# Will this change to a Trainium2 kernel pass its check?

The kernel runs 3 model parts in a row (tinystar, lstm, stablelm) on the 8 cores of one Trainium2 chip. It is written with Tile and Bass and kept as a source tree under src/, which a build step joins into one file. The check builds it, runs it in the instruction-level simulator with the race detector on, and compares the outputs with a reference. The source before the change passes.

## The change

~~~diff
--- a/src/common/order.py
+++ b/src/common/order.py
@@ -28,6 +28,7 @@
 class Section:
     def __init__(self, lanes, name):
         self.lanes, self.name, self.keys, self.credits, self.arrivals = lanes, name, {}, {}, {}
+        self.ends, self.hands = {}, []
         self.pe, self.act, self.dve, self.pool, self.sp = lanes.pe, lanes.act, lanes.dve, lanes.pool, lanes.sp
     def _all(self):
         return [self.pe, self.act, self.dve, self.pool, self.sp, *self.lanes.dmas]
@@ -37,8 +38,10 @@
         self.guard = self.lanes.tc.tile_critical(name=self.name, done=self.keys)
         self.guard.__enter__()
         return self
-    def done(self, lane, *tensors, at=None):
-        self.keys.setdefault((lane.sem, lane.n if at is None else at), []).extend(t[:] for t in tensors)
+    def done(self, lane, *tensors):
+        self.ends.setdefault(lane, {}).update((t.name, t) for t in tensors)
+    def hand(self, lane, *tensors, skip=0):
+        self.hands.append((lane, lane.n + skip, tensors))
     def give(self, what, lane, n=None):
         self.credits.setdefault(what, []).append((lane, lane.n if n is None else n))
     def claim(self, lane, *what):
@@ -55,8 +58,10 @@
         return n
     def __exit__(self, *args):
         if args[0] is None:
+            for lane, n, tensors in self.hands:
+                self.keys.setdefault((lane.sem, min(n, lane.n)), []).extend(t[:] for t in tensors)
             for lane in self._all():
                 if lane.n:
-                    self.keys.setdefault((lane.sem, lane.n), [])
+                    self.keys.setdefault((lane.sem, lane.n), []).extend(t[:] for t in self.ends.get(lane, {}).values())
         return self.guard.__exit__(*args)
 
--- a/src/common/stream.py
+++ b/src/common/stream.py
@@ -9,7 +9,7 @@
     def __init__(self, tensors):
         self.tensors, self.put, self.got = tensors, 0, 0
     def free(self, s, *tensors):
-        s.done(s.pe, *tensors)
+        s.hand(s.pe, *tensors)
         for t in tensors:
             s.give(t.name, s.pe)
     def load(self, view):
@@ -37,7 +37,7 @@
             s.claim(s.sp, *load.names)
             for out, in_ in load.copies:
                 s.load(lane, out, in_)
-            s.done(lane, load.tensor)
+            s.hand(lane, load.tensor)
             s.arrivals.setdefault(load.tensor.name, []).append((lane, lane.n))
             self.sent += 1
 
--- a/src/lstm/cell.py
+++ b/src/lstm/cell.py
@@ -23,7 +23,8 @@
                              skip_group_check=True)
         last = nc.tensor.matmul(out, lhsT=p.b_in[:, q * P:(q + 1) * P], rhs=c.ones[:, 0:len(steps) * SEQS], start=False, stop=False,
                                 skip_group_check=True)
-    s.done(s.pe, p.w_in, p.b_in, p.xs[i], c.ones, arena.pairs[i % 2], at=s.pe.mark(last))
+    s.pe.mark(last)
+    s.done(s.pe, p.w_in, p.b_in, p.xs[i], c.ones, arena.pairs[i % 2])
 def back(s, arena, p, i, t, state):
     nc, gates = s.lanes.nc, gates_of(arena, i)
     for q in (IN, FORGET, OUT, CELL):
@@ -33,8 +34,8 @@
                                     stop=k == KT - 1, skip_group_check=True)
             if q == IN and k == 0:
                 first = s.pe.mark(last)
-    s.done(s.pe, p.w_back, arena.pairs[i % 2], at=s.pe.mark(last))
-    return first, s.pe.n
+    s.done(s.pe, p.w_back, arena.pairs[i % 2])
+    return first, s.pe.mark(last)
 def advance(s, arena, p, i, t, ready):
     nc, gates = s.lanes.nc, gates_of(arena, i)
     view = gates.rearrange("p (q n) -> p q n", n=PITCH)[:, :, t * SEQS:(t + 1) * SEQS]
@@ -43,6 +44,7 @@
     sig = s.act.mark(nc.scalar.activation(p.gate[:, 0:3, :], view[:, 0:3, :], Act.Sigmoid))
     tan = s.act.mark(nc.scalar.activation(p.gate[:, CELL, :], view[:, CELL, :], Act.Tanh))
     s.give(("gates", i % 2), s.act, tan)
+    s.hand(s.act, arena.pairs[i % 2])
     s.dve.wait(s.act, sig)
     s.dve.mark(nc.vector.tensor_tensor(p.prod[:, 1, :], p.gate[:, FORGET, :], old[:], Alu.mult))
     s.dve.wait(s.act, tan)
@@ -52,8 +54,8 @@
     s.act.wait(s.dve, n)
     n = s.act.mark(nc.scalar.activation(p.prod[:, 0, :], new[:], Act.Tanh))
     s.dve.wait(s.act, n)
-    s.done(s.act, p.prod, new)
+    s.hand(s.act, p.gate, p.prod, new)
     s.dve.mark(nc.vector.tensor_tensor(p.send[t][:], p.gate[:, OUT, :], p.prod[:, 0, :], Alu.mult))
-    s.done(s.dve, p.gate, p.prod, p.send[t], *p.cell)
-    s.done(s.act, p.gate, arena.pairs[i % 2])
+    s.hand(s.dve, p.send[t])
+    s.hand(s.dve, p.gate, p.prod, *p.cell, skip=1)
 
--- a/src/lstm/plan.py
+++ b/src/lstm/plan.py
@@ -21,8 +21,9 @@
         self.w_own = const.take("ls_w_own", [P, KT, P], BF16)
         self.b_in = const.take("ls_b_in", [1, 4 * P], BF16)
         self.b_own = const.take("ls_b_own", [P, 1], F32)
-        self.w_in = arena.region("ring").take("ls_w_in", [P, KT, 4 * P], BF16)
-        self.w_back = arena.region("ring", skip=9 * 1024).take("ls_w_back", [P, KT, 4 * P], BF16)
+        raw = arena.region("raw")
+        self.w_in = raw.take("ls_w_in", [P, KT, 4 * P], BF16)
+        self.w_back = raw.take("ls_w_back", [P, KT, 4 * P], BF16)
         self.h0 = [arena.region("ring", skip=(8 + 9 * i) * 1024).take(f"ls_h0{i}", [SEQS, HID // 2], BF16) for i in range(2)]
         late = arena.region("ring", skip=62 * 1024)
         self.c0 = late.take("ls_c0", [SEQS, P], BF16)
--- a/src/lstm/project.py
+++ b/src/lstm/project.py
@@ -23,7 +23,8 @@
     s.give(bank, s.act, s.act.mark(nc.scalar.copy(p.y1[i][:].rearrange("p t u -> p (t u)"), ps)))
     s.done(s.pe, p.w_own, p.state[i], p.yt, c.ident, arena.pairs[bank // 2])
     s.done(s.dve, p.yt, p.b_own, p.xown, arena.pairs[bank // 2])
-    s.done(s.act, p.y1[i], arena.pairs[bank // 2])
+    s.hand(s.act, p.y1[i])
+    s.done(s.act, arena.pairs[bank // 2])
 def first_rows(s, arena, c, p, bank):
     nc = s.lanes.nc
     ps = arena.bank16(bank)[:, 0:P]
@@ -32,5 +33,5 @@
     s.dve.wait(s.pe, n)
     s.give(bank, s.dve, s.dve.mark(nc.vector.tensor_copy(p.first[:], ps)))
     s.done(s.pe, p.yt)
-    s.done(s.dve, p.first)
+    s.hand(s.dve, p.first)
 
--- a/src/schedule.py
+++ b/src/schedule.py
@@ -23,9 +23,9 @@
     w_q, w_k, w_v, w_o = stablelm_load.weights(ins, sl)
     slots = ts.slots.tensors
     w_back, w_in, h0a, h0b, c0, *rest = lstm_load.loads(ins, c, ls)
-    start = [w_v.over(slots[6]), w_in.over(slots[0]), w_back.over(slots[1]), h0a.over(slots[0]), h0b.over(slots[1]), c0.over(slots[6]), *rest]
+    start = [*rest, c0.over(slots[6]), w_v.over(slots[6]), h0a.over(slots[0]), w_q.over(slots[0]), h0b.over(slots[1]), w_k.over(slots[1])]
     wkv, w_q1, w_o1 = second[:3]
-    return [*first, *keys[0], *keys[1], wkv, w_q1, w_o1, *second[3:9], w_q, w_k, *keys[2], *keys[3], *second[9:], *keys[4], *start,
+    return [*first, *keys[0], *keys[1], wkv, w_q1, w_o1, *second[3:9], w_back, w_in, *keys[2], *keys[3], *second[9:], *keys[4], *start,
             *(half for pair in keys[5:] for half in pair), *values, w_o]
 def run(tc, ins, outs):
     nc = tc.nc
--- a/src/stablelm/attend.py
+++ b/src/stablelm/attend.py
@@ -120,5 +120,6 @@
         s.dve.wait(s.pe, n)
         s.dve.mark(nc.vector.tensor_copy(p.mixt[half][:].rearrange("p u b -> p (u b)"), out))
         s.done(s.pe, p.m1, p.stack, p.mixb, self.c.ident, *self.arena.pairs[0:2])
-        s.done(s.dve, p.mix32, p.mixb, p.mixt[half], p.stat, p.qkv, *self.arena.pairs[0:2])
+        s.hand(s.dve, p.mixt[half])
+        s.done(s.dve, p.mix32, p.mixb, p.stat, p.qkv, *self.arena.pairs[0:2])
 
--- a/src/stablelm/plan.py
+++ b/src/stablelm/plan.py
@@ -1,7 +1,7 @@
 from src.common.types import BF16, F32, P
 from src.stablelm.config import BATCH, CHUNK, GROUPS, HALF, HEADS, KT, OWN, PER, ROT, RUN
 KB = 1024
-VALUES = (("ring", 18 * KB), ("ring", 27 * KB), ("ring", 36 * KB), ("ring", 45 * KB), ("raw", 0), ("raw", 8 * KB), ("ring", 54 * KB), ("ring", 0))
+VALUES = (("ring", 18 * KB), ("ring", 27 * KB), ("ring", 36 * KB), ("ring", 45 * KB), ("raw", 0), ("ring", 0), ("ring", 54 * KB), ("raw", 8 * KB))
 class Plan:
     def __init__(self, arena):
         const = arena.region("const", skip=14 * KB + 512)
@@ -13,9 +13,7 @@
         self.stack = const.take("sl_stack", [P, OWN // HEADS], BF16)
         self.place = const.take("sl_place", [P, PER], F32)
         self.quarter = const.take("sl_quarter", [P, GROUPS], F32)
-        raw = arena.region("raw")
-        self.w = [raw.take(f"sl_w{n}", [P, KT, OWN], BF16) for n in "qk"]
-        self.w.append(arena.region("ring", skip=54 * KB).take("sl_wv", [P, KT, OWN], BF16))
+        self.w = [arena.region("ring", skip=skip * KB).take(f"sl_w{n}", [P, KT, OWN], BF16) for n, skip in (("q", 0), ("k", 9), ("v", 54))]
         self.w_o = arena.region("ring", skip=9 * KB).take("sl_w_o", [P, KT, OWN], BF16)
         keys = arena.region("keys")
         self.keys = [keys.take(f"sl_k{i}", [P, CHUNK, RUN], BF16) for i in range(BATCH // CHUNK)]
--- a/src/tinystar/project.py
+++ b/src/tinystar/project.py
@@ -26,7 +26,8 @@
     n = chain(s, out, lambda k: p.wkv[l][:, k, :], p, tiles)
     s.dve.wait(s.pe, n)
     s.dve.mark(s.lanes.nc.vector.tensor_scalar(p.kv[:], out, p.vec[l][:, B_KV:B_KV + 1], None, Alu.add))
-    s.done(s.dve, p.kv, arena.pairs[0])
+    s.hand(s.dve, p.kv)
+    s.done(s.dve, arena.pairs[0])
     s.done(s.pe, p.wkv[l], arena.pairs[0])
 def queries(s, arena, p, l, w, tiles):
     nc = s.lanes.nc
~~~

## Review

The diff drops at= from done, which now takes the lane's count at section exit, and moves a number of other done calls to hand, which stores lane.n plus skip and clamps it when the section exits. This look at src/common/order.py asks how a lane counts its marks, what mark returns, and what the guard receives as keys.

~~~text
$ cat -n src/common/order.py | sed -n '1,64p'
1	class Lane:
2	    def __init__(self, engine, sem):
3	        self.engine, self.sem, self.n, self.seen = engine, sem, 0, {}
4	    def mark(self, inst, by=1):
5	        inst.then_inc(self.sem, by)
6	        self.n += by
7	        return self.n
8	    def wait(self, other, n):
9	        if n > self.seen.get(other, 0):
10	            self.engine.wait_ge(other.sem, n)
11	            self.seen[other] = n
12	    def wait_self(self):
13	        self.wait(self, self.n)
14	class Lanes:
15	    def __init__(self, tc):
16	        nc = tc.nc
17	        self.tc, self.nc = tc, nc
18	        self.pe = Lane(nc.tensor, tc.alloc_semaphore("lane_pe"))
19	        self.act = Lane(nc.scalar, tc.alloc_semaphore("lane_act"))
20	        self.dve = Lane(nc.vector, tc.alloc_semaphore("lane_dve"))
21	        self.pool = Lane(nc.gpsimd, tc.alloc_semaphore("lane_pool"))
22	        self.sp = Lane(nc.sync, None)
23	        self.dmas = []
24	    def dma(self, name):
25	        lane = Lane(None, self.tc.alloc_semaphore(name))
26	        self.dmas.append(lane)
27	        return lane
28	class Section:
29	    def __init__(self, lanes, name):
30	        self.lanes, self.name, self.keys, self.credits, self.arrivals = lanes, name, {}, {}, {}
31	        self.pe, self.act, self.dve, self.pool, self.sp = lanes.pe, lanes.act, lanes.dve, lanes.pool, lanes.sp
32	    def _all(self):
33	        return [self.pe, self.act, self.dve, self.pool, self.sp, *self.lanes.dmas]
34	    def __enter__(self):
35	        for lane in self._all():
36	            lane.n, lane.seen = 0, {}
37	        self.guard = self.lanes.tc.tile_critical(name=self.name, done=self.keys)
38	        self.guard.__enter__()
39	        return self
40	    def done(self, lane, *tensors, at=None):
41	        self.keys.setdefault((lane.sem, lane.n if at is None else at), []).extend(t[:] for t in tensors)
42	    def give(self, what, lane, n=None):
43	        self.credits.setdefault(what, []).append((lane, lane.n if n is None else n))
44	    def claim(self, lane, *what):
45	        for one in what:
46	            for other, n in self.credits.pop(one, ()):
47	                lane.wait(other, n)
48	    def arrived(self, lane, tensor):
49	        for dma, n in self.arrivals.get(tensor.name, ()):
50	            lane.wait(dma, n)
51	    def load(self, lane, out, in_, *tensors, engine=None):
52	        n = lane.mark((engine or self.lanes.nc.sync).dma_start(out=out, in_=in_), 16)
53	        if tensors:
54	            self.done(lane, *tensors)
55	        return n
56	    def __exit__(self, *args):
57	        if args[0] is None:
58	            for lane in self._all():
59	                if lane.n:
60	                    self.keys.setdefault((lane.sem, lane.n), [])
61	        return self.guard.__exit__(*args)
~~~

mark adds to lane.n on each instruction, the old done fixed the count at its call, and at section exit each lane with a nonzero count gets its final count as a key. The diff also moves ls_w_in, ls_w_back, sl_wq, sl_wk and VALUES between ring and raw. This look at src/lstm/plan.py, from its hunk, asks which ring and raw bytes each LSTM tile takes.

~~~text
$ cat -n src/lstm/plan.py | sed -n '1,60p'
1	from src.common.types import BF16, F32, P
2	from src.lstm.config import FT, HID, KT, PER, SEQS, STEPS
3	class Plan:
4	    def __init__(self, arena):
5	        early = arena.region("act", skip=3072)
6	        self.xt = [early.take(f"ls_xt{n}", [P, 8, FT * PER], BF16) for n in range(STEPS)]
7	        act = arena.region("act", skip=12 * 1024)
8	        self.state = [act.take(f"ls_state{i}", [P, 2, KT, SEQS], BF16) for i in range(4)]
9	        self.h0t = act.take("ls_h0t", [P, KT, SEQS], BF16)
10	        self.xs = [act.take(f"ls_xs{i}", [P, 2, FT, SEQS], BF16) for i in range(4)]
11	        self.xown = act.take("ls_xown", [P, STEPS, SEQS], BF16)
12	        self.send = [act.take(f"ls_send{i}", [P, SEQS], BF16) for i in range(2)]
13	        self.cell = [act.take(f"ls_cell{i}", [P, SEQS], F32) for i in range(2)]
14	        self.gate = act.take("ls_gate", [P, 4, SEQS], F32)
15	        self.prod = act.take("ls_prod", [P, 2, SEQS], F32)
16	        self.xsend = act.take("ls_xsend", [P, STEPS, FT, PER], BF16)
17	        self.yt = act.take("ls_yt", [P, 2, SEQS], BF16)
18	        self.y1 = [act.take(f"ls_y1{i}", [SEQS, 2, P], BF16) for i in range(4)]
19	        self.y0 = arena.region("act", skip=46080).take("y0", [P, FT * P], BF16)
20	        const = arena.region("const", skip=11 * 1024)
21	        self.w_own = const.take("ls_w_own", [P, KT, P], BF16)
22	        self.b_in = const.take("ls_b_in", [1, 4 * P], BF16)
23	        self.b_own = const.take("ls_b_own", [P, 1], F32)
24	        self.w_in = arena.region("ring").take("ls_w_in", [P, KT, 4 * P], BF16)
25	        self.w_back = arena.region("ring", skip=9 * 1024).take("ls_w_back", [P, KT, 4 * P], BF16)
26	        self.h0 = [arena.region("ring", skip=(8 + 9 * i) * 1024).take(f"ls_h0{i}", [SEQS, HID // 2], BF16) for i in range(2)]
27	        late = arena.region("ring", skip=62 * 1024)
28	        self.c0 = late.take("ls_c0", [SEQS, P], BF16)
29	        self.b_row = late.take("ls_b_row", [1, P], BF16)
30	        self.first = late.take("ls_first", [P, P], BF16)
~~~

src/lstm/plan.py line 24 to 30 gives w_in at ring 0, w_back at ring 9 KB, the two h0 tiles at 8 KB and 17 KB, and late tiles from 62 KB. From the region names there, this look asks where the regions are defined and which plans place tiles in raw, ring or keys across src/, with the sizes HID, KT, OWN and SEQS.

~~~text
$ grep -rnE 'region\(|"raw"|VALUES|^[A-Z, ]+ = .*[0-9]|self\.slots|slots\.tensors' src
src/outputs.py:4:PARTS = 8
src/tinystar/config.py:1:LAYERS = 2
src/tinystar/config.py:2:TOKENS, D, HEADS, E, FFN = 1024, 768, 12, 64, 3072
src/tinystar/config.py:3:KT = D // 128
src/tinystar/config.py:4:EPS = 1e-5
src/tinystar/config.py:5:SCALE = 0.125
src/tinystar/config.py:6:NEG = -1e30
src/tinystar/config.py:7:JT = 8
src/tinystar/config.py:8:HALF = D // 2
src/tinystar/config.py:9:GROUPS, PER = 3, 4
src/tinystar/config.py:10:ROWS = 32
src/tinystar/config.py:12:VECTORS = 61
src/tinystar/start.py:33:    gap = arena.region("act", skip=36 * 1024).take("gap", [P, 2 * P], F32)
src/tinystar/plan.py:6:        act = arena.region("act")
src/tinystar/plan.py:10:        act = arena.region("act", skip=12 * 1024)
src/tinystar/plan.py:31:        const = arena.region("const", skip=2048)
src/tinystar/plan.py:33:        late = arena.region("act", skip=43904)
src/tinystar/plan.py:40:        ring = arena.region("ring")
src/tinystar/plan.py:41:        self.slots = Slots([ring.take(f"ts_w{i}", [P, 6, D], BF16) for i in range(7)])
src/tinystar/attend.py:4:PASS = (0, 2, 1, 3)
src/schedule.py:17:SENDS = 2 + STEPS + STEPS + 1 + PARTS + STEPS // 2 + 2 + 1
src/schedule.py:24:    slots = ts.slots.tensors
src/common/arena.py:2:KB = 1024
src/common/arena.py:3:SIZES = {F32: 4, BF16: 2, U8: 1}
src/common/arena.py:8:    "raw": (80 * KB + 47616, 16 * KB),
src/common/arena.py:11:END = 160 * KB + 47616
src/common/arena.py:31:    def region(self, name, skip=0):
src/common/stream.py:1:RING = 10
src/common/consts.py:7:        region = arena.region("const")
src/common/consts.py:12:        scratch = arena.region("ring")
src/common/types.py:4:CORES = 8
src/common/types.py:5:P = 128
src/lstm/config.py:1:STEPS, SEQS, HID = 8, 96, 1024
src/lstm/config.py:2:KT = HID // 128
src/lstm/config.py:3:FT = 6
src/lstm/config.py:5:GATES = (0, 1, 3, 2)
src/lstm/config.py:6:IN, FORGET, OUT, CELL = range(4)
src/lstm/config.py:7:PITCH = 256
src/lstm/config.py:8:EARLY = 4
src/lstm/plan.py:5:        early = arena.region("act", skip=3072)
(71 lines in all)
~~~

src/common/arena.py line 8 puts raw at 80 KB plus 47616 with 16 KB, and src/tinystar/plan.py line 41 lays seven slots of 6 times 768 times 2, or 9216, bytes from ring 0; the cut list left other placements unseen. From the diff's schedule hunk, this look asks how src/schedule.py orders loads, sections and the overlay tests that over names.

~~~text
$ cat -n src/schedule.py | sed -n '1,80p'
1	from src.common.arena import Arena
2	from src.common.consts import Consts
3	from src.common.exchange import Exchange
4	from src.common.order import Lanes, Section
5	from src.common.stream import Stream
6	from src.duet import Duet
7	from src.outputs import PARTS, Outputs
8	from src.lstm import load as lstm_load
9	from src.lstm.config import STEPS
10	from src.lstm.plan import Plan as LstmPlan
11	from src.stablelm import load as stablelm_load
12	from src.stablelm.keys import Keys
13	from src.stablelm.plan import Plan as StablelmPlan
14	from src.tinystar import layers as tinystar
15	from src.tinystar import load as tinystar_load
16	from src.tinystar.plan import Plan as TinystarPlan
17	SENDS = 2 + STEPS + STEPS + 1 + PARTS + STEPS // 2 + 2 + 1
18	def all_loads(ins, c, ts, ls, sl):
19	    first, second = tinystar_load.loads(ins, ts, 0), tinystar_load.loads(ins, ts, 1)
20	    halves = stablelm_load.cache(sl.keys, ins["stablelm_k_past"], 2)
21	    keys = [halves[i:i + 2] for i in range(0, len(halves), 2)]
22	    values = stablelm_load.cache(sl.values, ins["stablelm_v_past"], 2)
23	    w_q, w_k, w_v, w_o = stablelm_load.weights(ins, sl)
24	    slots = ts.slots.tensors
25	    w_back, w_in, h0a, h0b, c0, *rest = lstm_load.loads(ins, c, ls)
26	    start = [w_v.over(slots[6]), w_in.over(slots[0]), w_back.over(slots[1]), h0a.over(slots[0]), h0b.over(slots[1]), c0.over(slots[6]), *rest]
27	    wkv, w_q1, w_o1 = second[:3]
28	    return [*first, *keys[0], *keys[1], wkv, w_q1, w_o1, *second[3:9], w_q, w_k, *keys[2], *keys[3], *second[9:], *keys[4], *start,
29	            *(half for pair in keys[5:] for half in pair), *values, w_o]
30	def run(tc, ins, outs):
31	    nc = tc.nc
32	    arena, lanes = Arena(nc), Lanes(tc)
33	    ts, ls, sl = TinystarPlan(arena), LstmPlan(arena), StablelmPlan(arena)
34	    outputs = Outputs(nc, outs)
35	    c = Consts(lanes, arena)
36	    stream = Stream(lanes)
37	    stream.add(all_loads(ins, c, ts, ls, sl))
38	    keys = Keys(lanes, arena, c, sl)
39	    buffers = [*(t[:] for t in (*ts.kvall, *ls.xt, *ls.state, sl.x, *sl.mixall, sl.y2all)), *outputs.buffers()]
40	    vectors = lanes.dma("sl_vectors")
41	    with Exchange(tc, SENDS, buffers) as exchange:
42	        def between():
43	            with Section(lanes, "sl_small") as s:
44	                stablelm_load.small(s, ins, sl, vectors)
45	        def before_last():
46	            with Section(lanes, "sl_columns") as s:
47	                stablelm_load.columns(s, arena, c, sl, 4)
48	        tinystar.run(lanes, arena, c, ts, stream, exchange, ins, between, before_last, keys)
49	        Duet(lanes, arena, c, ls, sl, keys, stream, exchange).run(ts.x, outputs)
50	    nc.sync.dma_start(out=outs[2][:, :], in_=sl.y2all[:].rearrange("b r n -> b (r n)"))
~~~

src/schedule.py lines 26 to 29 show the old w_in and w_back carried over() against slots 0 and 1, while the diff sends both without over, right after second[3:9]. From Stream at line 5 and over, this look at src/common/stream.py asks how copies queue, which DMA lane each load gets, and what claims hold one back.

~~~text
$ cat -n src/common/stream.py | sed -n '1,60p'
1	RING = 10
2	class Load:
3	    def __init__(self, tensor, *copies):
4	        self.tensor, self.copies, self.names = tensor, copies, [tensor.name]
5	    def over(self, *tensors):
6	        self.names += [t.name for t in tensors]
7	        return self
8	class Slots:
9	    def __init__(self, tensors):
10	        self.tensors, self.put, self.got = tensors, 0, 0
11	    def free(self, s, *tensors):
12	        s.done(s.pe, *tensors)
13	        for t in tensors:
14	            s.give(t.name, s.pe)
15	    def load(self, view):
16	        self.put += 1
17	        t = self.tensors[(self.put - 1) % len(self.tensors)]
18	        return Load(t, (t[:], view))
19	    def halves(self, low, high):
20	        load = self.load(low)
21	        half = load.tensor.shape[0] // 2
22	        return Load(load.tensor, (load.tensor[0:half], low), (load.tensor[half:], high))
23	    def take(self):
24	        self.got += 1
25	        return self.tensors[(self.got - 1) % len(self.tensors)]
26	class Stream:
27	    def __init__(self, lanes):
28	        self.lanes = lanes
29	        self.rings = [lanes.dma(f"ring{i}") for i in range(RING)]
30	        self.loads, self.sent = [], 0
31	    def add(self, loads):
32	        self.loads += loads
33	    def pump(self, s, n=1):
34	        for load in self.loads[self.sent:self.sent + n]:
35	            lane = self.rings[self.sent % RING]
36	            s.sp.wait(lane, lane.n)
37	            s.claim(s.sp, *load.names)
38	            for out, in_ in load.copies:
39	                s.load(lane, out, in_)
40	            s.done(lane, load.tensor)
41	            s.arrivals.setdefault(load.tensor.name, []).append((lane, lane.n))
42	            self.sent += 1
~~~

Stream lines 34 to 42: each load waits for its ring lane's count in the section, if that is not zero, then claims only the names it carries, in list order. The hazard: rest now precedes c0.over(slots[6]) and w_v.over(slots[6]), and ls_b_row lies at ring 62 KB plus 256, inside slot 6 (54 to 63 KB). From lstm_load.loads at schedule line 25, this look asks what rest holds.

~~~text
$ cat -n src/lstm/load.py | sed -n '1,50p'
1	import concourse.bass as bass
2	from src.common.stream import Load
3	from src.common.types import P
4	from src.lstm.config import GATES, HID
5	def gate_columns(pid, w, src):
6	    view = src.rearrange("(k p) (g c u) -> p g c k u", p=P, g=4, c=8)
7	    return Load(w, *((w[:, :, q * P:(q + 1) * P], view[:, g, bass.ds(pid, 1), :, :].rearrange("p c k u -> p (c k) u")) for q, g in enumerate(GATES)))
8	def own(pid, view):
9	    return view[:, bass.ds(pid, 1)]
10	def loads(ins, c, p):
11	    bias = ins["lstm_b_in"].rearrange("(o g c u) -> o g c u", o=1, g=4, c=8)
12	    b_in = Load(p.b_in, *((p.b_in[:, q * P:(q + 1) * P], bias[:, g, bass.ds(c.pid, 1), :].rearrange("o c u -> o (c u)")) for q, g in enumerate(GATES)))
13	    c0 = own(c.pid, ins["lstm_c0"].rearrange("b (c u) -> b c u", c=8)).rearrange("b c u -> b (c u)")
14	    b_row = own(c.pid, ins["lstm_b_o"].rearrange("(o c n) -> o c n", o=1, c=8)).rearrange("o c n -> o (c n)")
15	    w_own = own(c.pid, ins["lstm_w_o"].rearrange("(k p) (c u) -> p c k u", p=P, c=8)).rearrange("p c k u -> p (c k) u")
16	    h0 = [Load(t, (t[:], ins["lstm_h0"][:, i * HID // 2:(i + 1) * HID // 2])) for i, t in enumerate(p.h0)]
17	    return [gate_columns(c.pid, p.w_back, ins["lstm_w_back"]), gate_columns(c.pid, p.w_in, ins["lstm_w_in"]), *h0, Load(p.c0, (p.c0[:], c0)),
18	            Load(p.b_row, (p.b_row[:], b_row)), b_in, Load(p.w_own, (p.w_own[:], w_own))]
~~~

Line 18 puts Load(p.b_row) first in rest, with no over, so it claims nothing about slot 6. Whether that bites turns on whether slot 6 is freed in the section that pumps the load. From Stream.pump and Slots.free and take, this look asks where pump, free, take, halves and Section stand in src/, and with which counts.

~~~text
$ grep -rnE 'pump\(|\.free\(|slots\.take|\.take\(\)|halves\(|slots\.load|with Section|region\("raw|\.over\(|RING' src
src/duet.py:12:    def pump(self, n):
src/duet.py:13:        return lambda s: self.stream.pump(s, n)
src/duet.py:43:            (self.pump(1), self.second_drive, self.own_inputs(0), self.by_step(2), self.by_step(3), self.drive(1, low), self.turn(1)),
src/duet.py:44:            (self.pump(1), self.own_inputs(1), self.drive(1, high), self.turn(3)),
src/duet.py:45:            (self.pump(1), self.project(0), self.first_rows, self.by_step(4), self.by_step(5), self.drive(2, low), self.turn(2)),
src/duet.py:46:            (self.pump(1), self.own_inputs(2), self.drive(2, high), self.statistics, self.by_step(6), self.by_step(7), self.turn(3)),
src/duet.py:47:            (self.pump(1), self.own_inputs(3), self.turned, self.drive(3, low), self.turn(2)),
src/duet.py:48:            (self.pump(1), self.drive(3, high), self.qkv(0)),
src/duet.py:49:            (self.pump(1), self.qkv(1), self.project(1), self.turn(1)),
src/duet.py:50:            (self.pump(1), self.qkv(2), self.project(2)),
src/duet.py:64:        with Section(lanes, "wait") as s:
src/duet.py:70:        with Section(lanes, "last_rows") as s:
src/duet.py:71:            self.stream.pump(s, len(self.stream.loads) - self.stream.sent)
src/duet.py:77:        with Section(lanes, "decode") as s:
src/tinystar/start.py:37:    with Section(lanes, "start") as s:
src/tinystar/start.py:39:        stream.pump(s, 2)
src/tinystar/start.py:52:    with Section(lanes, "masks") as s:
src/tinystar/start.py:57:    with Section(lanes, "vectors") as s:
src/tinystar/project.py:47:    p.slots.free(s, w)
src/tinystar/project.py:53:    with Section(lanes, f"project{l}") as s:
src/tinystar/project.py:60:        queries(s, arena, p, l, p.slots.take(), tiles)
src/tinystar/ffn.py:36:                p.slots.free(s, weights[t // 6])
src/tinystar/ffn.py:46:    with Section(lanes, f"out{l}") as s:
src/tinystar/ffn.py:47:        w_o = p.slots.take()
src/tinystar/ffn.py:49:        p.slots.free(s, w_o)
src/tinystar/ffn.py:50:        stream.pump(s, loads[0])
src/tinystar/ffn.py:55:    with Section(lanes, f"ffn{l}") as s:
src/tinystar/ffn.py:60:        ups = [p.slots.take() for _ in range(4)]
src/tinystar/ffn.py:64:        stream.pump(s, loads[1])
src/tinystar/ffn.py:65:        downs = [p.slots.take() for _ in range(4)]
src/tinystar/ffn.py:67:        p.slots.free(s, *downs)
src/tinystar/attend.py:136:    with Section(lanes, f"attend{l}") as s:
src/tinystar/attend.py:140:        stream.pump(s, loads)
src/tinystar/load.py:42:    loads = [p.slots.load(view("tinystar_w_q")), p.slots.halves(w_o[0], w_o[1])]
src/tinystar/load.py:43:    return loads + [p.slots.load(up[:, :, b * D:(b + 1) * D]) for b in range(4)] + [p.slots.load(down[b]) for b in range(4)]
src/tinystar/out.py:9:    with Section(lanes, "round") as s:
src/schedule.py:26:    start = [w_v.over(slots[6]), w_in.over(slots[0]), w_back.over(slots[1]), h0a.over(slots[0]), h0b.over(slots[1]), c0.over(slots[6]), *rest]
src/schedule.py:43:            with Section(lanes, "sl_small") as s:
src/schedule.py:46:            with Section(lanes, "sl_columns") as s:
src/common/stream.py:1:RING = 10
(53 lines in all)
~~~

ffn.py lines 36, 60, 64 and 65 put the up-slot frees, a pump and four down slots in one ffn section; load.py line 43 gives q, o, four ups, four downs per layer. From ffn.py line 64, this look at src/tinystar/ffn.py asks in what order the up slots are read and freed, and what stands before the pump.

~~~text
$ cat -n src/tinystar/ffn.py | sed -n '1,72p'
1	from src.common import norm
2	from src.common.order import Section
3	from src.common.types import P, Act, Alu
4	from src.tinystar.config import B_M, B_UP, D, EPS, FFN, G_M, HALF, KT
5	from src.tinystar.project import normed
6	UP_BANKS = (4, 5, 0, 1, 4, 5)
7	def residual(s, arena, c, p, l, lhs, weights, row, ready):
8	    nc, n = s.lanes.nc, 6 * len(weights)
9	    for h in range(2):
10	        cols, out = slice(h * HALF, (h + 1) * HALF), arena.bank(2 + h)[:, 0:HALF]
11	        for k in range(n):
12	            ready(k)
13	            s.arrived(s.pe, weights[k // 6])
14	            nc.tensor.matmul(out, lhsT=lhs[:, k, :], rhs=weights[k // 6][:, k % 6, cols], start=k == 0, stop=False)
15	        bias = p.rows[l][:, row + cols.start:row + cols.stop]
16	        m = s.pe.mark(nc.tensor.matmul(out, lhsT=c.ones[:, 0:P], rhs=bias, start=False, stop=True))
17	        s.dve.wait(s.pe, m)
18	        s.dve.mark(nc.vector.tensor_tensor(p.x[h][:], p.x[h][:], out, Alu.add))
19	        s.dve.wait_self()
20	        s.dve.mark(nc.vector.bn_stats(p.st[:, h, :], p.x[h][:]))
21	def up(s, arena, p, l, weights, tiles):
22	    nc, groups = s.lanes.nc, []
23	    for g, bank in enumerate(UP_BANKS):
24	        s.claim(s.pe, bank)
25	        if g >= 4:
26	            s.pe.wait(s.act, groups[g - 4])
27	        for i in range(4):
28	            t = 4 * g + i
29	            w = weights[t // 6][:, :, t % 6::6]
30	            for k in range(KT):
31	                s.pe.wait(*tiles[k])
32	                last = nc.tensor.matmul(arena.bank(bank)[:, i * P:(i + 1) * P], lhsT=w[:, k, :], rhs=p.ht[:, k, :], start=k == 0, stop=k == KT - 1)
33	            if i == 3 or t % 6 == 5:
34	                n = s.pe.mark(last)
35	            if t % 6 == 5:
36	                p.slots.free(s, weights[t // 6])
37	        s.act.wait(s.pe, n)
38	        for i in range(4):
39	            t = 4 * g + i
40	            n = s.act.mark(nc.scalar.activation(p.hid[:, t, :], arena.bank(bank)[:, i * P:(i + 1) * P], Act.Gelu_apprx_tanh,
41	                                                bias=p.vec[l][:, B_UP + t:B_UP + t + 1]))
42	        groups.append(n)
43	    return groups
44	def run(lanes, arena, c, p, l, cached, stream, loads):
45	    pairs = arena.pairs
46	    with Section(lanes, f"out{l}") as s:
47	        w_o = p.slots.take()
48	        residual(s, arena, c, p, l, p.mix, [w_o], 0, lambda k: None)
49	        p.slots.free(s, w_o)
50	        stream.pump(s, loads[0])
51	        norm.finish_stats(s, p, EPS)
52	        s.done(s.pe, p.mix, p.rows[l], c.ones, pairs[1])
53	        s.done(s.dve, pairs[1], *p.x)
54	    norm.power(lanes, c, p)
55	    with Section(lanes, f"ffn{l}") as s:
56	        if l:
57	            cached.turn(s, 3, (s.act,))
58	        tiles = normed(s, arena, c, p, l, G_M, B_M)
59	        s.done(s.dve, p.mv, p.xn)
60	        ups = [p.slots.take() for _ in range(4)]
61	        groups = up(s, arena, p, l, ups, tiles)
62	        s.done(s.pe, p.ht, p.xn, pairs[0], pairs[2], pairs[3])
63	        s.done(s.act, p.ht, p.hid, p.vec[l], pairs[0], pairs[2], pairs[3])
64	        stream.pump(s, loads[1])
65	        downs = [p.slots.take() for _ in range(4)]
66	        residual(s, arena, c, p, l, p.hid, downs, D, lambda k: s.pe.wait(s.act, groups[k // 4]))
67	        p.slots.free(s, *downs)
68	        s.done(s.pe, p.hid, p.rows[l], pairs[1], c.ident, c.ones)
69	        norm.finish_stats(s, p, EPS)
70	        s.done(s.dve, p.ht, p.vec[l], pairs[1], pairs[3], *p.x)
~~~

ffn.py lines 35 to 36 free the ups at t of 5, 11, 17 and 23, and line 64 pumps after; normed stands ahead. Slots 5, 6, 0, 1 are layer 1's ups from the load order, so b_row could land while slot 6 is read. From the loads arguments on lines 50 and 64, this look at src/tinystar/layers.py asks for the pump counts.

~~~text
$ cat -n src/tinystar/layers.py | sed -n '1,50p'
1	from src.tinystar import attend, ffn, project, start
2	from src.tinystar.config import E, LAYERS
3	def run(lanes, arena, c, p, stream, exchange, ins, between, before_last, keys):
4	    gap, vectors = start.run(lanes, arena, c, p, stream, ins)
5	    for l in range(LAYERS):
6	        project.run(lanes, arena, c, p, l, keys)
7	        exchange.gather(p.kvall[l][:], p.kv[:])
8	        if l == 0:
9	            start.later(lanes, arena, c, p, ins, gap, vectors)
10	        attend.run(lanes, arena, c, p, l, stream, (7, 12)[l])
11	        if l == 0:
12	            start.second_vectors(lanes, arena, c, p)
13	            lanes.nc.gpsimd.memset(p.qt[E:E + 1, :, :], 0.0)
14	            between()
15	        else:
16	            before_last()
17	        ffn.run(lanes, arena, c, p, l, keys, stream, ((1, 8), (1, 12))[l])
~~~

Pumps are 2, 7, 1, 8, 12, 1, then 12 in ffn1, so which loads share ffn1 depends on the lengths of first, second and each keys pair; whether keys[4] claims anything also matters for b_row. From all_loads, this look asks for each Load constructor, cache, keys placement, remaining at= callers, and where the tiles named by done get a name.

~~~text
$ grep -rnE 'Load\(|def cache|\.over|give\(|"keys"|at=|\.name\b|alloc_|return \[|return loads|pairs = |claim\(s\.sp' src
src/duet.py:20:        return lambda s: s.give(("inputs", n // 2), s.dve, cell.by_step(s, s.dve, self.ls, n // 2, n % 2))
src/outputs.py:11:        return [self.y0[:, :, :], *(t[:, :, :] for t in self.y1)]
src/tinystar/ffn.py:45:    pairs = arena.pairs
src/tinystar/load.py:10:    return Load(p.wkv[l], (p.wkv[l][:, :, 0:E], view("tinystar_w_k")), (p.wkv[l][:, :, E:P], view("tinystar_w_v")))
src/tinystar/load.py:43:    return loads + [p.slots.load(up[:, :, b * D:(b + 1) * D]) for b in range(4)] + [p.slots.load(down[b]) for b in range(4)]
src/tinystar/load.py:45:    return [key_value_weights(ins, p, l), *blocks(ins, p, l)]
src/schedule.py:26:    start = [w_v.over(slots[6]), w_in.over(slots[0]), w_back.over(slots[1]), h0a.over(slots[0]), h0b.over(slots[1]), c0.over(slots[6]), *rest]
src/schedule.py:28:    return [*first, *keys[0], *keys[1], wkv, w_q1, w_o1, *second[3:9], w_q, w_k, *keys[2], *keys[3], *second[9:], *keys[4], *start,
src/common/arena.py:9:    "keys": (96 * KB + 47616, 64 * KB),
src/common/arena.py:14:        self.arena, self.name, self.at, self.end = arena, name, start, start + size
src/common/arena.py:21:        assert self.at <= self.end, f"{name} ends {self.at - self.end} bytes behind region {self.name}"
src/common/arena.py:27:        self.slab = nc.alloc_sbuf_tensor("arena", [P, END + 32], U8)
src/common/arena.py:28:        self.pairs = [nc.alloc_psum_tensor(f"banks{2 * i}{2 * i + 1}", [P, 1024], F32) for i in range(4)]
src/common/arena.py:30:        return self.nc.alloc_sbuf_tensor_at(name, list(shape), dtype, offset=self.base + at)
src/common/stream.py:4:        self.tensor, self.copies, self.names = tensor, copies, [tensor.name]
src/common/stream.py:6:        self.names += [t.name for t in tensors]
src/common/stream.py:14:            s.give(t.name, s.pe)
src/common/stream.py:18:        return Load(t, (t[:], view))
src/common/stream.py:22:        return Load(load.tensor, (load.tensor[0:half], low), (load.tensor[half:], high))
src/common/stream.py:37:            s.claim(s.sp, *load.names)
src/common/stream.py:41:            s.arrivals.setdefault(load.tensor.name, []).append((lane, lane.n))
src/common/order.py:18:        self.pe = Lane(nc.tensor, tc.alloc_semaphore("lane_pe"))
src/common/order.py:19:        self.act = Lane(nc.scalar, tc.alloc_semaphore("lane_act"))
src/common/order.py:20:        self.dve = Lane(nc.vector, tc.alloc_semaphore("lane_dve"))
src/common/order.py:21:        self.pool = Lane(nc.gpsimd, tc.alloc_semaphore("lane_pool"))
src/common/order.py:25:        lane = Lane(None, self.tc.alloc_semaphore(name))
src/common/order.py:30:        self.lanes, self.name, self.keys, self.credits, self.arrivals = lanes, name, {}, {}, {}
src/common/order.py:33:        return [self.pe, self.act, self.dve, self.pool, self.sp, *self.lanes.dmas]
src/common/order.py:37:        self.guard = self.lanes.tc.tile_critical(name=self.name, done=self.keys)
src/common/order.py:40:    def done(self, lane, *tensors, at=None):
src/common/order.py:42:    def give(self, what, lane, n=None):
src/common/order.py:49:        for dma, n in self.arrivals.get(tensor.name, ()):
src/common/exchange.py:16:        inc = self.cc.remote_dma_broadcast_einops(every, mine, remote_sem=sem, repeat=pattern)
src/lstm/project.py:23:    s.give(bank, s.act, s.act.mark(nc.scalar.copy(p.y1[i][:].rearrange("p t u -> p (t u)"), ps)))
src/lstm/project.py:33:    s.give(bank, s.dve, s.dve.mark(nc.vector.tensor_copy(p.first[:], ps)))
src/lstm/cell.py:26:    s.done(s.pe, p.w_in, p.b_in, p.xs[i], c.ones, arena.pairs[i % 2], at=s.pe.mark(last))
src/lstm/cell.py:36:    s.done(s.pe, p.w_back, arena.pairs[i % 2], at=s.pe.mark(last))
src/lstm/cell.py:45:    s.give(("gates", i % 2), s.act, tan)
src/lstm/load.py:7:    return Load(w, *((w[:, :, q * P:(q + 1) * P], view[:, g, bass.ds(pid, 1), :, :].rearrange("p c k u -> p (c k) u")) for q, g in enumerate(GATES)))
src/lstm/load.py:12:    b_in = Load(p.b_in, *((p.b_in[:, q * P:(q + 1) * P], bias[:, g, bass.ds(c.pid, 1), :].rearrange("o c u -> o (c u)")) for q, g in enumerate(GATES)))
(77 lines in all)
~~~

tinystar/load.py line 45 makes first and second 11 loads each, and arena.py line 28 makes pairs from named PSUM tensors; the cut list left cache and the stablelm loads unseen. From stablelm_load in schedule lines 20 to 23, this look at src/stablelm/load.py asks whether a keys pair is two loads and whether any claim before b_row waits on slot 6.

~~~text
$ cat -n src/stablelm/load.py | sed -n '1,45p'
1	import concourse.bass as bass
2	from src.common.stream import Load
3	from src.common.types import P, Alu
4	from src.stablelm.config import BATCH, CHUNK, E, GROUPS, KT, OWN, PER
5	def small(s, ins, p, lane):
6	    for n, name in enumerate(("stablelm_g_a", "stablelm_b_a")):
7	        s.load(lane, p.rows[n * KT:(n + 1) * KT, :], ins[name].rearrange("(r p) -> r p", p=P))
8	    for n, name in enumerate(("stablelm_b_q", "stablelm_b_k", "stablelm_b_v")):
9	        s.load(lane, p.bias[:, n * OWN:(n + 1) * OWN], ins[name].rearrange("(o n) -> o n", o=1))
10	    for n, name in enumerate(("stablelm_cos", "stablelm_cos", "stablelm_sin", "stablelm_sin")):
11	        s.load(lane, p.cs16[:, n, :], ins[name][0:1, :].partition_broadcast(P).rearrange("p o n -> p (o n)"))
12	    s.done(lane, p.rows, p.bias, p.cs16)
13	def columns(s, arena, c, p, bank):
14	    nc, n = s.lanes.nc, 2 * KT
15	    ps = arena.bank16(bank)[:, 0:n]
16	    k = s.pe.mark(nc.tensor.transpose(ps, p.rows[:], c.ident[0:n, 0:n]))
17	    s.dve.mark(nc.vector.tensor_copy(p.cs[:], p.cs16[:]))
18	    for h in range(2):
19	        rows = slice(h * E, (h + 1) * E)
20	        s.dve.mark(nc.vector.tensor_copy(p.stack[rows, :], c.ident[rows, rows]))
21	    s.dve.mark(nc.vector.memset(p.quarter[:], 0.0))
22	    s.dve.wait_self()
23	    s.dve.mark(nc.vector.tensor_scalar(p.cs[:, 2, :], p.cs[:, 2, :], -1.0, None, Alu.mult))
24	    for g in range(GROUPS):
25	        rows = slice(g * PER, (g + 1) * PER)
26	        s.dve.mark(nc.vector.tensor_copy(p.place[rows, :], c.ident[rows, rows]))
27	        s.dve.mark(nc.vector.memset(p.quarter[rows, g:g + 1], 1.0))
28	    s.dve.wait(s.pe, k)
29	    s.dve.mark(nc.vector.tensor_copy(p.vec[:], ps))
30	    s.done(s.pe, p.rows, arena.pairs[bank // 2])
31	    s.done(s.dve, p.vec, p.cs, p.cs16, p.stack, p.place, p.quarter, c.ident, arena.pairs[bank // 2])
32	def cache(tensors, src, parts=1):
33	    n = CHUNK // parts
34	    view = lambda b: src[b:b + n].rearrange("b h (hi lo) e -> (h hi) b (lo e)", lo=4)
35	    return [Load(t, (t[:, k * n:(k + 1) * n, :], view(CHUNK * i + k * n))) for i, t in enumerate(tensors) for k in range(parts)]
36	def weights(ins, p):
37	    view = lambda name: ins["stablelm_w_" + name].rearrange("(k p) n -> p k n", p=P)
38	    return [Load(t, (t[:], view(name))) for t, name in zip((*p.w, p.w_o), "qkvo")]
39	def own_input(s, c, p, lane):
40	    src = p.x[:].rearrange("b (q r) n -> b q (r n)", r=2)[:, bass.ds(c.pid % 4, 1), :]
41	    s.load(lane, p.xown[:], src.rearrange("b q n -> b (q n)"), p.xown, p.x)
~~~

cache makes two loads per tile with no over, so b_row is load 34 and ffn1 pumps 31 to 42; those lines show only down3 carrying a slot name before it, and it lands in slot 5. From order.py line 37, this look asks what lib/concourse says tile_critical does with done keys and with accesses inside one section.

~~~text
$ grep -rnE 'tile_critical|critical.*done|done.*critical|early.*key|(raise|assert).*critical' lib/concourse
(library or docs, not printed)
~~~

Those lines did not show tile_critical's done rules, so a refusal stays open. The b_row overwrite of slot 6 fires on the lines read. Reuse of raw and ring by the values and the early key releases remain open, since duet.py sections were not read. Does the check report a race at the ls_b_row load?

## Verdict

1. The change drops the explicit counts of done, moves other done calls to hand, swaps w_in and w_back with w_q and w_k between ring and raw, and sends rest at the front of start.
2. Before, w_v.over(slots[6]) led start (schedule.py 26), so sync claimed slot 6 before b_row. Now b_row leads, and lstm/load.py 18 gives it no over; stream.py 37 claims only its own name.
3. Memory: b_row sits at ring 62 KB + 256 (lstm/plan.py 27-29). Slot 6 spans 54 to 63 KB (tinystar/plan.py 41), so b_row covers row k=5, columns 384-511 on partition 0.
4. Section: the list before b_row holds 11+2+2+3+6+2+2+2+2+2 = 34 loads. Pumps before ffn1 send 2+7+1+8+12+1 = 31; ffn1 sends 12, loads 31-42. b_row is load 34, inside ffn1.
5. Slots: layer 1 ups are loads 12-15 of 20, in slots 5, 6, 0, 1. down3 claims slot 5, freed at t=5; slot 6 is read for t=6-11 (ffn.py 27-36). Ring 4 last carried load 24, and lane.n is 0 in ffn1, so stream.py 36 adds no wait. The keys[4] loads carry no slot name. The b_row DMA can write while PE reads slot 6: fires.
6. Within one section, ring lanes are waited before reuse (stream.py 36). Values over w_in and w_back, the skip=1 releases, and a scheduler refusal are open; they weigh less.

Forecast: data race.

## The check

~~~text
tile_stack_tinystar_lstm_stablelm.py: 33 modules, 1512 lines
E   concourse.bass_interp.WorkerRaceCondition: Worker process crashed during simulation: 1 (exit code 1), 2 (exit code 1), 3 (exit code 1), 4 (exit code 1), 5 (exit code 1), 6 (exit code 1), 7 (exit code 1), 8 (exit code 1)
E   Worker 1 raised bass_rust.RaceCondition: Single-core race (core 0)
E   WRITE(timed_kernel/ls_b_row_177) without proper synchronization with prior op READ(timed_kernel/ts_w6_137) which is PE instruction #813, but this WRITE is only synchronized with PE instructions through #807. The current op is SDMA packets on HWDGE queue of SP (qSPDynamicHW) engines 0 (#66 on engine 0).
E   Prior Instruction I-1877 :  PE Matmult out=[dt.float32@banks45_set+768:[[1024, 128], [1, 128]]] in=[dt.bfloat16@timed_kernel/ts_ht_101_set+640:[[768, 128], [1, 128]], dt.bfloat16@timed_kernel/ts_w6_137_set+3840:[[4608, 128], [6, 128]]] start_tensor_calc=False stop_tensor_calc=True tile_size=(128, 128) tile_position=(0, 0)  layer=timed_kernel
E   Current Instruction I-2011 :  SP DMACopy wait:S[ring4]>=96 out=[dt.bfloat16@timed_kernel/ls_b_row_177_set:[[128, 1], [1, 128]], R64[SP_bcreg0_lo:SP_bcreg0_hi]] in=[dt.bfloat16@lstm_b_o_set:R[SP_tmp_5247][[128, 1], [1, 128]], R64[SP_bcreg0_lo:SP_bcreg0_hi]] queue=qSPDynamicHW mode=Copy oob_is_err=True cce_op=AluOpType.bypass single_packet=False ant_dge_precooked=True  update:S[ring4]+=16 layer=timed_kernel
E   Prior READ AP: PhysicalAccessPattern(ap=[[4608, 128], [6, 128]], offset=3840, dtype=dt.bfloat16, dynamic_ap_info=None, memref='timed_kernel/ts_w6_137', memsetref='timed_kernel/ts_w6_137_set', shape_register=None, bass_ap=None)
E   Current WRITE AP: PhysicalAccessPattern(ap=[[128, 1], [1, 128]], offset=0, dtype=dt.bfloat16, dynamic_ap_info=None, memref='timed_kernel/ls_b_row_177', memsetref='timed_kernel/ls_b_row_177_set', shape_register=None, bass_ap=None)
E   Shadow view of prior READ:931
E   Shadow view of current WRITE:1072
E   Prior Instruction Traceback:
E     File "test_sim_stack_tinystar_lstm_stablelm.py", line 1161, in test_tile_stack_tinystar_lstm_stablelm
E       _rtest()
E     File "test_sim_stack_tinystar_lstm_stablelm.py", line 867, in test_tile_stack_tinystar_lstm_stablelm
E       _ret = tile_stack_tinystar_lstm_stablelm_kernel(tc, ins, outs)
E     File "src/main.py:9, in tile_stack_tinystar_lstm_stablelm_kernel
E       schedule__run(tc, ins, outs)
E     File "src/schedule.py:48, in schedule__run
E       tinystar_layers__run(lanes, arena, c, ts, stream, exchange, ins, between, before_last, keys)
E     File "src/tinystar/layers.py:17, in tinystar_layers__run
E       tinystar_ffn__run(lanes, arena, c, p, l, keys, stream, ((1, 8), (1, 12))[l])
E     File "src/tinystar/ffn.py:61, in tinystar_ffn__run
E       groups = tinystar_ffn__up(s, arena, p, l, ups, tiles)
E     File "src/tinystar/ffn.py:32, in tinystar_ffn__up
E       last = nc.tensor.matmul(arena.bank(bank)[:, i * common_types__P:(i + 1) * common_types__P], lhsT=w[:, k, :], rhs=p.ht[:, k, :], start=k == 0, stop=k == tinystar_config__KT - 1)
E   Current Instruction Traceback:
E     File "test_sim_stack_tinystar_lstm_stablelm.py", line 1161, in test_tile_stack_tinystar_lstm_stablelm
E       _rtest()
E     File "test_sim_stack_tinystar_lstm_stablelm.py", line 867, in test_tile_stack_tinystar_lstm_stablelm
E       _ret = tile_stack_tinystar_lstm_stablelm_kernel(tc, ins, outs)
E     File "src/main.py:9, in tile_stack_tinystar_lstm_stablelm_kernel
E       schedule__run(tc, ins, outs)
E     File "src/schedule.py:48, in schedule__run
E       tinystar_layers__run(lanes, arena, c, ts, stream, exchange, ins, between, before_last, keys)
E     File "src/tinystar/layers.py:17, in tinystar_layers__run
E       tinystar_ffn__run(lanes, arena, c, p, l, keys, stream, ((1, 8), (1, 12))[l])
E     File "src/tinystar/ffn.py:64, in tinystar_ffn__run
E       stream.pump(s, loads[1])
E     File "src/common/stream.py:39, in pump
E       s.load(lane, out, in_)
E     File "src/common/order.py:55, in load
E       n = lane.mark((engine or self.lanes.nc.sync).dma_start(out=out, in_=in_), 16)
E   caused by RuntimeError: in instruction I-2011: OpDebugInfo(OpDebugInfoData { op_name: None, tensorizer_id: None, filename: Some("tile_stack_tinystar_lstm_stablelm.py"), lineno: Some(104), bass_funcname: Some("common_order__Section.load"), kernel_name: Some("test_tile_stack_tinystar_lstm_stablelm:timed_kernel"), 
E   (The other workers' errors are in this exception's `raised`, and on stderr.)
1 failed
~~~

## Finding the cause

Yes: the detector reports the ls_b_row write unordered with PE #813's read of ts_w6, synchronized through #807. Left open was whether the values over w_in and w_back, now in raw, are ordered. From src/duet.py line 71, this look asks in which section the final values are pumped and where the LSTM weights are last used.

~~~text
$ cat -n src/duet.py | sed -n '1,80p'
1	from src.common import norm
2	from src.common.order import Section
3	from src.lstm import cell, project, start, steps
4	from src.stablelm import attend, heads, load, output
5	class Duet:
6	    def __init__(self, lanes, arena, c, ls, sl, keys, stream, exchange):
7	        self.lanes, self.arena, self.c, self.ls, self.sl, self.stream, self.exchange = lanes, arena, c, ls, sl, stream, exchange
8	        self.keys = keys
9	        self.own = [lanes.dma(f"own{i}") for i in range(5)]
10	    def turn(self, n):
11	        return lambda s: self.keys.turn(s, n)
12	    def pump(self, n):
13	        return lambda s: self.stream.pump(s, n)
14	    def drive(self, i, quarters, step=(0, 1)):
15	        return lambda s: cell.drive(s, self.arena, self.c, self.ls, i, quarters, step)
16	    def second_drive(self, s):
17	        s.pe.wait(s.dve, 2)
18	        self.drive(0, range(4), (1,))(s)
19	    def by_step(self, n):
20	        return lambda s: s.give(("inputs", n // 2), s.dve, cell.by_step(s, s.dve, self.ls, n // 2, n % 2))
21	    def own_inputs(self, i):
22	        def piece(s):
23	            s.sp.wait(s.dve, s.dve.n)
24	            project.own_columns(s, self.c, self.ls, i, self.own[i])
25	        return piece
26	    def project(self, i):
27	        return lambda s: project.pair(s, self.arena, self.c, self.ls, i, 7)
28	    def first_rows(self, s):
29	        project.first_rows(s, self.arena, self.c, self.ls, 6)
30	    def statistics(self, s):
31	        heads.statistics(s, self.sl)
32	        load.own_input(s, self.c, self.sl, self.own[4])
33	    def turned(self, s):
34	        heads.turned(s, self.arena, self.c, self.sl)
35	    def qkv(self, part):
36	        return lambda s: heads.project(s, self.arena, self.c, self.sl, part)
37	    def spread(self, s):
38	        n = heads.rotate(s, self.sl)
39	        heads.spread(s, self.arena, self.c, self.sl, n)
40	    def pieces(self):
41	        low, high = (0, 1), (2, 3)
42	        return (
43	            (self.pump(1), self.second_drive, self.own_inputs(0), self.by_step(2), self.by_step(3), self.drive(1, low), self.turn(1)),
44	            (self.pump(1), self.own_inputs(1), self.drive(1, high), self.turn(3)),
45	            (self.pump(1), self.project(0), self.first_rows, self.by_step(4), self.by_step(5), self.drive(2, low), self.turn(2)),
46	            (self.pump(1), self.own_inputs(2), self.drive(2, high), self.statistics, self.by_step(6), self.by_step(7), self.turn(3)),
47	            (self.pump(1), self.own_inputs(3), self.turned, self.drive(3, low), self.turn(2)),
48	            (self.pump(1), self.drive(3, high), self.qkv(0)),
49	            (self.pump(1), self.qkv(1), self.project(1), self.turn(1)),
50	            (self.pump(1), self.qkv(2), self.project(2)),
51	        )
52	    def sends(self):
53	        ls, sl, gather = self.ls, self.sl, self.exchange.gather
54	        inputs = lambda n: lambda: start.send_inputs(ls, self.exchange, n)
55	        tokens = lambda n: lambda: self.outputs.tokens(self.exchange, ls, n)
56	        rows = lambda i: lambda: self.outputs.rows(self.exchange, ls, i)
57	        return ((inputs(4), inputs(5)), (inputs(6), inputs(7)), (lambda: gather(sl.x[:], ls.first[:]),), (tokens(0), tokens(1)),
58	                (tokens(2), tokens(3), rows(0)), (tokens(4), tokens(5)), (tokens(6), tokens(7), rows(1)), (rows(2),))
59	    def run(self, x, outputs):
60	        self.outputs = outputs
61	        lanes, arena, c, ls, sl = self.lanes, self.arena, self.c, self.ls, self.sl
62	        start.turned(lanes, arena, c, ls, x, self.exchange)
63	        start.start_state(lanes, arena, c, ls)
64	        with Section(lanes, "wait") as s:
65	            self.keys.turn(s, 5)
66	        for n, (pieces, sends) in enumerate(zip(self.pieces(), self.sends())):
67	            steps.run(lanes, arena, c, ls, n, self.exchange, pieces, sends)
68	            if n == 3:
69	                norm.power(lanes, c, sl)
70	        with Section(lanes, "last_rows") as s:
71	            self.stream.pump(s, len(self.stream.loads) - self.stream.sent)
72	            self.keys.turn(s, 32 - self.keys.next)
73	            self.spread(s)
74	            self.project(3)(s)
75	        outputs.rows(self.exchange, ls, 3)
76	        outputs.store(0)
77	        with Section(lanes, "decode") as s:
78	            d = attend.Decode(s, arena, c, sl)
79	            d.prepare()
80	            for g in range(4):
~~~

duet.py line 71 pumps what is left in last_rows, a section after the eight steps, so values 1 to 7 are issued after the LSTM weights' step sections; how Tile orders sections was not read. One way to close the reported race is a claim of slot 6 before ls_b_row. Does the check pass once ls_b_row carries that claim and follows c0?

The detector names the DMA write of ls_b_row on ring4, pumped at src/tinystar/ffn.py line 64, against the read of ts_w6 by PE instruction #813 at ffn.py line 32; the write is synchronized only through #807. ls_b_row lies at ring 62 KB + 256, inside slot 6 (54 to 63 KB). Its Load in src/lstm/load.py line 18 has no over, so Stream.pump claims only its own name. It was safe while w_v.over(slots[6]) stood earlier in start, since the sync engine had then waited for slot 6. The changed start line in src/schedule.py moved *rest, whose first load is ls_b_row, ahead of c0.over(slots[6]) and w_v.over(slots[6]), so no load ahead of it in ffn1 claims slot 6.

~~~diff
--- a/src/schedule.py
+++ b/src/schedule.py
@@ -22,8 +22,8 @@
     values = stablelm_load.cache(sl.values, ins["stablelm_v_past"], 2)
     w_q, w_k, w_v, w_o = stablelm_load.weights(ins, sl)
     slots = ts.slots.tensors
-    w_back, w_in, h0a, h0b, c0, *rest = lstm_load.loads(ins, c, ls)
-    start = [*rest, c0.over(slots[6]), w_v.over(slots[6]), h0a.over(slots[0]), w_q.over(slots[0]), h0b.over(slots[1]), w_k.over(slots[1])]
+    w_back, w_in, h0a, h0b, c0, b_row, *rest = lstm_load.loads(ins, c, ls)
+    start = [*rest, c0.over(slots[6]), b_row.over(slots[6]), w_v.over(slots[6]), h0a.over(slots[0]), w_q.over(slots[0]), h0b.over(slots[1]), w_k.over(slots[1])]
     wkv, w_q1, w_o1 = second[:3]
     return [*first, *keys[0], *keys[1], wkv, w_q1, w_o1, *second[3:9], w_back, w_in, *keys[2], *keys[3], *second[9:], *keys[4], *start,
             *(half for pair in keys[5:] for half in pair), *values, w_o]
~~~

The race on ls_b_row and ts_w6 disappears, because the sync engine waits for slot 6 at c0 before it issues ls_b_row. The check likely passes; a second fault from the early releases or the moved values is possible, since not every section was read.

~~~text
tile_stack_tinystar_lstm_stablelm.py: 33 modules, 1512 lines
Relative error of output 0 in the simulator: 4.693e-03
Relative error of output 1 in the simulator: 4.977e-03
Relative error of output 2 in the simulator: 6.113e-03
1 passed
~~~

## Why

In src/schedule.py the change put *rest, whose first load is ls_b_row, ahead of c0.over(slots[6]) and w_v.over(slots[6]). That tile lies at ring 62 KB + 256, inside ts_w6 (54 to 63 KB), and its Load carried no over, so Stream.pump claimed its own name alone. In the changed run, RaceCondition named the ls_b_row write, synchronized with PE through #807, against the ts_w6 read by PE #813. The patched run passed with ls_b_row behind c0.over(slots[6]) and given its own over(slots[6]); the patch made both edits together, so the runs do not isolate either. In these versions, the ls_b_row load raced when it stood in start ahead of both c0 and w_v, which carry over(slots[6]), and held when it stood behind at least one of them.

Read before the verdict: src/common/order.py:1-64, src/lstm/plan.py:1-60, src/schedule.py:1-80, src/common/stream.py:1-60, src/lstm/load.py:1-50, src/tinystar/ffn.py:1-72, src/tinystar/layers.py:1-50, src/stablelm/load.py:1-45.
